# Will this change to a Trainium2 kernel pass its check?

The kernel runs 4 model parts in a row (aimv2, gmlpb, mamba370, rnnt) on the 8 cores of one Trainium2 chip. It is written with Tile and Bass and kept as a source tree under src/, which a build step joins into one file. The check builds it, runs it in the instruction-level simulator with the race detector on, and compares the outputs with a reference. The source before the change passes.

## The change

~~~diff
--- a/src/aimv2/dense.py
+++ b/src/aimv2/dense.py
@@ -60,7 +60,7 @@
         for _ in range(2):
             turned = turn.copy(nc.vector, k.dve)
         k.stream.issue("mwo01")
-        last = warm(k, k.bank[4], 8)
+        last = warm(k, k.bank[4], 18)
         finished(k, ["wposT", "bank0", "bank1"], turned, (k.pe, last))
         finished(k, "bank2", (k.act, done[2]), (k.pe, last))
 
--- a/src/aimv2/project.py
+++ b/src/aimv2/project.py
@@ -1,6 +1,7 @@
 from src.common.dims import ABC, ACT, ALU, D, F32
 from src.common.flips import flip, flip_out
 from src.common.norms import rstd
+from src.common.section import finished
 def project(k):
     nc, pe, dve = k.nc, k.pe, k.dve
     x0, x1 = k["x1_0"], k["x1_1"]
@@ -47,6 +48,7 @@
     act.hold(nc.vector, ready)
     c = dve(nc.vector.scalar_tensor_tensor(h1[:], x1[:], st[:, 5:6], k["gm_1"][:], ALU.mult, ALU.mult))
     dve.hold(nc.tensor, c)
+    finished(k, ["xo_0", "xo_1", "gm_0", "gm_1"], (dve, c))
     view, c = flip(k, k.bank[0], h1[:], 128, 4)
     pe.hold(nc.vector, c)
     for n in range(2):
--- a/src/common/exchange.py
+++ b/src/common/exchange.py
@@ -1,11 +1,9 @@
 def send(k, *moves):
     with k.tc.collective(replica_groups=[list(range(8))], shared_outs=[m[0] for m in moves], sems=len(moves)) as cc:
-        counts = []
         for sem, (out, src, pattern) in zip(cc.sems, moves):
             pattern, *sizes = pattern.split(";")
             how = "rearrange" if "S" in pattern.split("->")[0] else "repeat"
             sizes = {name: int(n) for name, n in (s.split("=") for s in sizes)}
-            counts.append(cc.remote_dma_broadcast_einops(out, src, remote_sem=sem, sizes=sizes or None, **{how: pattern}))
-        for sem, count, (out, _, _) in zip(cc.sems, counts, moves):
+            count = cc.remote_dma_broadcast_einops(out, src, remote_sem=sem, sizes=sizes or None, **{how: pattern})
             cc.wait_inc(sem, count, acquire=[out])
 
--- a/src/common/kit.py
+++ b/src/common/kit.py
@@ -17,10 +17,11 @@
         self.arena = Arena(tc.nc)
         self.bank = Banks(self)
         self.plan = {n: p for plan in plans for n, p in plan.items()}
-        self.kept, self.used, self.loose = {}, None, set()
+        self.kept, self.used = {}, None
         self.pe, self.act, self.dve, self.pool = self.engine_lanes = [Lane(tc, n) for n in ("pe", "act", "dve", "pool")]
         self.io = [Lane(tc, f"io{i}") for i in range(11)]
         self.lanes = [*self.engine_lanes, *self.io]
+        self.loose = set(self.io)
     def place(self, name, offset, shape, dtype=BF16):
         t = self.kept[name] = self.arena.place(name, offset, shape, dtype)
         if self.used is not None:
--- a/src/common/outputs.py
+++ b/src/common/outputs.py
@@ -1,25 +1,29 @@
 from src.common import exchange
 from src.common.dims import A, AB, ABC, BF16, CORES, D, SEQ
+def on_first(k):
+    return k.tc.If(k.nc.sync.partition_id() == 0)
 def gather(k, *sources):
     out = [k.nc.dram_tensor(name, [CORES, *t.shape], BF16) for name, t in sources]
     exchange.send(k, *[(g[:], t, "R p f -> S R p f") for g, (_, t) in zip(out, sources)])
     return out
 def store(k, out, g, rows):
     start = k.nc.sync.dma_start
-    start(out=out[0:480, :].rearrange("(i c j) f -> c i (j f)", c=CORES, j=SEQ), in_=g[:, 0:A, :].rearrange("c (i j) f -> c i (j f)", j=SEQ))
-    if rows >= AB:
+    with on_first(k):
+        start(out=out[0:480, :].rearrange("(i c j) f -> c i (j f)", c=CORES, j=SEQ), in_=g[:, 0:A, :].rearrange("c (i j) f -> c i (j f)", j=SEQ))
         start(out=out[480:512, :].rearrange("(c r) f -> c r f", c=8), in_=g[:, A:AB, :])
-    if rows >= ABC:
-        start(out=out[512:768, :].rearrange("(c r) f -> c r f", c=8), in_=g[:, AB:ABC, :])
+        if rows == ABC:
+            start(out=out[512:768, :].rearrange("(c r) f -> c r f", c=8), in_=g[:, AB:ABC, :])
 def gather_halves(k, y3):
     out = [k.nc.dram_tensor(f"y3_{h}", [CORES, 32, 512], BF16) for h in range(2)]
     exchange.send(k, *[(g[:], y3[:, h, :], "R (j t) f -> S R t (j f);j=4") for h, g in enumerate(out)])
     return out
 def store_halves(k, out, halves):
-    for h, g in enumerate(halves):
-        rows = out[240 * h:240 * h + 240, :].rearrange("(i c j) f -> c i (j f)", c=CORES, j=SEQ)
-        k.nc.sync.dma_start(out=rows, in_=g[:, 0:30, :].rearrange("c (i j) f -> c i (j f)", j=SEQ))
+    with on_first(k):
+        for h, g in enumerate(halves):
+            rows = out[240 * h:240 * h + 240, :].rearrange("(i c j) f -> c i (j f)", c=CORES, j=SEQ)
+            k.nc.sync.dma_start(out=rows, in_=g[:, 0:30, :].rearrange("c (i j) f -> c i (j f)", j=SEQ))
 def store_last(k, out, g):
-    for n in range(2):
-        k.nc.sync.dma_start(out=out[768:1280, 512 * n:512 * n + 512].rearrange("(c r) f -> c r f", c=8), in_=g[:, D * n:D * n + D, :])
+    with on_first(k):
+        for n in range(2):
+            k.nc.sync.dma_start(out=out[768:1280, 512 * n:512 * n + 512].rearrange("(c r) f -> c r f", c=8), in_=g[:, D * n:D * n + D, :])
 
--- a/src/gmlpb/dense_out.py
+++ b/src/gmlpb/dense_out.py
@@ -21,7 +21,8 @@
         pe.hold(nc.vector, c)
         c = dve(nc.vector.tensor_tensor(y[:], k.bank[5][0:ABC, :], k["y0_0"][:, 0:512], ALU.add))
         finished(k, "y1", (dve, c))
+        warm(k, k.bank[4], 8)
         finished(k, "send4", (dve, norm_in(k, c, k.bank[6])))
-        warm(k, k.bank[4], 8)
+        warm(k, k.bank[4], 18)
         tap_diagonals(k)
 
--- a/src/gmlpb/spatial.py
+++ b/src/gmlpb/spatial.py
@@ -21,5 +21,5 @@
         finished(k, "send3", copied[2], copied[3])
         for b in range(4):
             finished(k, f"bank{b}", (pe, pe.n), copied[b])
-        warm(k, k.bank[4], 8)
+        warm(k, k.bank[4], 12)
 
--- a/src/mamba370/link.py
+++ b/src/mamba370/link.py
@@ -32,9 +32,11 @@
     for a in (0, 2, 1, 3):
         bank, at = places[a]
         pe.hold(nc.vector, counts[3] if a == 1 else counts[a])
-        if a < 3:
-            lo, n = BEHIND[a]
-            dve(nc.vector.tensor_copy(k["gto"][:, lo:lo + n], bank[:, at + 128:at + 128 + n]))
         last = dve(nc.vector.tensor_tensor(k["gtd"][:, a, :], bank[:, at:at + 128], k["causal"][:], ALU.mult))
-    return last
+    dve.hold(nc.scalar, last)
+    for a in range(3):
+        bank, at = places[a]
+        lo, n = BEHIND[a]
+        copied = act(nc.scalar.copy(k["gto"][:, lo:lo + n], bank[:, at + 128:at + 128 + n]))
+    return last, copied
 
--- a/src/mamba370/mix.py
+++ b/src/mamba370/mix.py
@@ -4,7 +4,7 @@
 class Mix:
     def __init__(self, k, banks, acc):
         self.k, self.ring, self.acc = k, Ring(banks), acc
-        self.scaled, self.read, self.exp, self.freed, self.out = {}, {}, {}, 0, {}
+        self.scaled, self.read, self.exp, self.joined = {}, {}, {}, {}
     def spread(self, h, ready):
         k, nc = self.k, self.k.nc
         bank = self.ring.take(nc.tensor)
@@ -12,7 +12,7 @@
         c = k.pe(nc.tensor.matmul(bank[:], k["identf"][0:4, h:h + 1].to_broadcast([4, 128]), k["run"][:], start=True, stop=True))
         self.scaled[h] = (bank, c)
     def fade(self, h):
-        k, nc, rc = self.k, self.k.nc, self.k["runc"]
+        k, nc, rc, i = self.k, self.k.nc, self.k["runc"], h % 2
         bank, c = self.scaled[h]
         k.pe.hold(nc.vector, c)
         if h:
@@ -21,36 +21,38 @@
             last = nc.vector.tensor_scalar(k["dg"][:, a, :], bank[:, 128 * a:128 * a + 128], rc[:, a, h:h + 1], 0.0, ALU.add, ALU.min)
         n = k.dve(last)
         k.pe.hold(nc.scalar, c)
-        k.dve.hold(nc.scalar, n)
-        diag = k.act(nc.scalar.activation(k["fdd"][:], k["dg"][:], ACT.Exp))
+        k.dve.hold(nc.scalar, max(n, self.joined.get(h - 2, 0)))
+        diag = k.act(nc.scalar.activation(k[f"fdd{i}"][:], k["dg"][:], ACT.Exp))
         for a, (lo, cols) in enumerate(BEHIND):
-            last = nc.scalar.activation(k["fdo"][:, lo:lo + cols], bank[:, 128 * a + 128:512], ACT.Exp, bias=rc[:, a, h:h + 1])
+            last = nc.scalar.activation(k[f"fdo{i}"][:, lo:lo + cols], bank[:, 128 * a + 128:512], ACT.Exp, bias=rc[:, a, h:h + 1])
         self.exp[h] = (diag, k.act(last))
         self.ring.give((k.act, self.exp[h][1]))
-        i = h % 2
-        k.act.hold(nc.vector, diag)
+    def join(self, h):
+        k, nc, i = self.k, self.k.nc, h % 2
+        k.act.hold(nc.vector, self.exp[h][1])
         if h > 1:
             k.pe.hold(nc.vector, self.read[h - 2])
-        k.dve(nc.vector.tensor_tensor(k[f"ltd{i}"][:], k["fdd"][:], k["gtd"][:], ALU.mult))
-        k.act.hold(nc.vector, self.exp[h][1])
-        self.freed = k.dve(nc.vector.tensor_tensor(k[f"lto{i}"][:], k["fdo"][:], k["gto"][:], ALU.mult))
+        k.dve(nc.vector.tensor_tensor(k[f"ltd{i}"][:], k[f"fdd{i}"][:], k["gtd"][:], ALU.mult))
+        self.joined[h] = k.dve(nc.vector.tensor_tensor(k[f"lto{i}"][:], k[f"fdo{i}"][:], k["gto"][:], ALU.mult))
     def product(self, h, ready):
         k, nc, i = self.k, self.k.nc, h % 2
         out = self.acc[h // 2][HEAD * i:HEAD * i + HEAD, :]
-        k.dve.hold(nc.tensor, max(self.freed, ready))
+        k.dve.hold(nc.tensor, max(self.joined[h], ready))
         for a in range(4):
             last = nc.tensor.matmul(out[:, 128 * a:128 * a + 128], k["vd"][:, a, h, :], k[f"ltd{i}"][:, a, :], start=a == 0, stop=False, skip_group_check=True)
             if a < 3:
                 lo, cols = BEHIND[a]
                 last = nc.tensor.matmul(out[:, 128 * a + 128:512], k["vd"][:, a, h, :], k[f"lto{i}"][:, lo:lo + cols], start=False, stop=a == 2, skip_group_check=True)
         self.read[h] = k.pe(last)
-    def finish(self, f):
+    def finish(self, f, engine, lane):
         k, nc, mix, send, zs = self.k, self.k.nc, self.k["mix"], self.k["send5"], self.k["zs"]
         k.pe.hold(nc.vector, self.read[2 * f + 1])
-        k.dve(nc.vector.scalar_tensor_tensor(mix[:], k["u"][:, f, :], k["skip"][:, f:f + 1], self.acc[f][:], ALU.mult, ALU.add))
-        k.dve.hold(nc.vector)
+        if f:
+            k.pool.hold(nc.vector)
+        c = k.dve(nc.vector.scalar_tensor_tensor(mix[:], k["u"][:, f, :], k["skip"][:, f:f + 1], self.acc[f][:], ALU.mult, ALU.add))
+        k.dve.hold(engine, c)
         view = lambda t: t.rearrange("p (i c j) -> p c i j", i=STEPS, c=CORES)
-        k.dve(nc.vector.tensor_tensor(send[:, :, f, 0:A].rearrange("p c (i j) -> p c i j", i=STEPS), view(mix[:, 0:480]), view(zs[:, f, 0:480]), ALU.mult))
+        lane(engine.tensor_tensor(send[:, :, f, 0:A].rearrange("p c (i j) -> p c i j", i=STEPS), view(mix[:, 0:480]), view(zs[:, f, 0:480]), ALU.mult))
         view = lambda t: t.rearrange("p (c j) -> p c j", c=CORES)
-        return k.dve(nc.vector.tensor_tensor(send[:, :, f, A:AB], view(mix[:, 480:512]), view(zs[:, f, 480:512]), ALU.mult))
+        return lane(engine.tensor_tensor(send[:, :, f, A:AB], view(mix[:, 480:512]), view(zs[:, f, 480:512]), ALU.mult))
 
--- a/src/mamba370/plan.py
+++ b/src/mamba370/plan.py
@@ -24,8 +24,10 @@
     "vd": (W + 52096, [128, 4, 4, 64], BF16),
     "gtd": (W + 54144, [128, 4, 128], BF16),
     "gto": (W + 55168, [128, 768], BF16),
-    "fdd": (W + 56704, [128, 4, 128], BF16),
-    "fdo": (W + 57728, [128, 768], BF16),
+    "fdd0": (W + 56704, [128, 4, 128], BF16),
+    "fdo0": (W + 57728, [128, 768], BF16),
+    "fdo1": (W + 16896, [128, 768], BF16),
+    "fdd1": (W + 18432, [128, 4, 128], BF16),
     "dg": (W + 59264, [128, 4, 128], F32),
     **{f"ltd{i}": (W + 61312 + 1024 * i, [128, 4, 128], BF16) for i in range(2)},
     **{f"lto{i}": (W + (63360 if i == 0 else 8192), [128, 768], BF16) for i in range(2)},
--- a/src/mamba370/sequence.py
+++ b/src/mamba370/sequence.py
@@ -1,5 +1,4 @@
-from src.aimv2.down import down_first, down_rest
-from src.common.feed import Feed
+from src.common.feed import warm
 from src.common.section import finished, section
 from src.mamba370 import link
 from src.mamba370.mix import Mix
@@ -13,41 +12,46 @@
             lane.hold(nc.tensor, c)
         ran = steps(k, p, k.bank[0])
         k.pe.hold(nc.sync)
-        k.stream.issue("rwo")
+        k.stream.issue("mwo10")
         nc.scalar.preload_act_table_set(EXP)
         p.tile(2, nc.scalar, k.act)
         p.tile(3, nc.vector, k.dve)
         p.tile(0, nc.scalar, k.act)
         p.conv(2)
-        cols = link.columns(k, ran, k.bank[0])
         p.tile(1, nc.scalar, k.act)
         p.conv(3)
+        link.columns(k, ran, k.bank[0])
         mix = Mix(k, k.bank[5:7], None)
         mix.spread(0, ran)
+        mix.fade(0)
         p.conv(0)
+        got, copied = link.links(k, p.u[3], [k.bank[1], k.bank[2], k.bank[0]])
         p.conv(1)
-        got = link.links(k, p.u[3], [k.bank[1], k.bank[2], k.bank[0]])
+        mix.spread(1, ran)
+        mix.fade(1)
         vd = link.values(k, p.u[1], k.bank[7])
+        mix.join(0)
         mix.acc = k.bank[3:5]
+        k.dve.hold(nc.tensor, got)
+        k.act.hold(nc.tensor, copied)
+        p.gate(0, k.bank[1])
         k.dve.hold(nc.tensor, p.u[1])
-        mix.fade(0)
-        mix.spread(1, ran)
-        k.dve.hold(nc.tensor, got)
-        p.gate(0, k.bank[1])
+        mix.product(0, vd)
+        mix.spread(2, ran)
+        mix.join(1)
         p.gate(1, k.bank[2])
         k.stream.release("wf", k.pe, k.pe.n)
-        feed = Feed(down_first(k, 1, k.bank[7], 2), down_rest(k, k.bank[0]))
-        k.dve.hold(nc.tensor)
-        feed.take(3)
-        for h in range(4):
-            mix.product(h, vd)
-            feed.take(4)
-            if h < 3:
-                mix.fade(h + 1)
-                if h < 2:
-                    mix.spread(h + 2, ran)
-            if h % 2:
-                end = mix.finish(h // 2)
-        finished(k, "send5", (k.dve, end))
-        feed.drain()
+        mix.fade(2)
+        mix.product(1, vd)
+        mix.spread(3, ran)
+        first = mix.finish(0, nc.gpsimd, k.pool)
+        mix.join(2)
+        mix.fade(3)
+        mix.product(2, vd)
+        mix.join(3)
+        mix.product(3, vd)
+        end = mix.finish(1, nc.vector, k.dve)
+        finished(k, "send5", (k.dve, end), (k.pool, first))
+        k.stream.issue("mwo11")
+        warm(k, k.bank[0], 14)
 
--- a/src/rnnt/last.py
+++ b/src/rnnt/last.py
@@ -1,4 +1,5 @@
-from src.common.dims import SIGMOID, LN_EXP
+from src.aimv2.down import down_first, down_rest
+from src.common.dims import LN_EXP, SIGMOID
 from src.common.feed import Feed
 from src.common.section import finished, section
 from src.mamba370 import own
@@ -10,7 +11,6 @@
     nc = k.nc
     with section(k, "last"):
         rows = biases(k, k.io[2])
-        k.stream.issue("rdn1")
         padded = k.pool(nc.gpsimd.memset(k["trC"][:], 0.0))
         nc.scalar.preload_act_table_set(LN_EXP)
         gained, squared = own.gains_out(k)
@@ -20,13 +20,17 @@
         nc.scalar.preload_act_table_set(SIGMOID)
         first.drain()
         ready = k.dve.n
+        k.stream.issue("mwo11")
         k.io[2].hold(nc.tensor, rows)
         ready = drive(k, ready)
         k.io[2].hold(nc.vector, rows)
         k.pool.hold(nc.vector, padded)
-        rest = Feed(own.w_out(k, 1, gained, lambda: None, k.bank[1]))
+        k.stream.issue("rup0")
+        k.stream.issue("rdn0")
+        rest = Feed(own.w_out(k, 1, gained, lambda: None, k.bank[1]), down_first(k, 1, k.bank[7], 2), down_rest(k, k.bank[0]))
         end = loop(k, ready, rest)
         rest.drain()
+        k.stream.issue("rdn1")
         nc.scalar.preload_act_table_set(LN_EXP)
         end = mlp(k, end)
         finished(k, "y3", (k.dve, end))
--- a/src/rnnt/loop.py
+++ b/src/rnnt/loop.py
@@ -41,7 +41,7 @@
             act(nc.scalar.activation((rg if bank is a else zg)[:], bank[:, 128:256] if bank is a else bank[:, 0:128], ACT.Sigmoid))
         if i + 1 < STEPS:
             drive_part(k, i + 1)
-        feed.take()
+        feed.take(3)
         act.hold(nc.vector, act.n - 1)
         dve(nc.vector.tensor_tensor(rn[:], rg[:], a[:, 0:128], ALU.mult))
         dve.hold(nc.vector)
--- a/src/rnnt/plan.py
+++ b/src/rnnt/plan.py
@@ -3,22 +3,22 @@
 from src.rnnt.config import DIM, GATES
 PLAN = {
     "rrow": (W + 16896, [1, GATES], BF16),
-    "rxT": (W, [128, 4, A], BF16),
-    "drive": (W + 512, [A, 3, DIM], BF16),
-    "trT": (W + 3584, [128, STEPS + 1, 128], BF16),
-    "state0": (W + 28672, [128, 128], F32),
-    "state1": (W + 29184, [128, 128], F32),
-    "hb": (W + 29696, [128, 128], BF16),
-    **{n: (W + 29952 + 512 * i, [128, 128], F32) for i, n in enumerate(("rg", "zg", "ng", "rn", "rn2", "zh", "omz", "nt"))},
-    "trC": (W + 34048, [128, 4, 64], BF16),
+    "rxT": (W + 41760, [128, 4, A], BF16),
+    "drive": (W + 42272, [A, 3, DIM], BF16),
+    "trT": (W + 45344, [128, STEPS + 1, 128], BF16),
+    "state0": (W + 48160, [128, 128], F32),
+    "state1": (W + 48672, [128, 128], F32),
+    "hb": (W + 49184, [128, 128], BF16),
+    **{n: (W + 49440 + 512 * i, [128, 128], F32) for i, n in enumerate(("rg", "zg", "ng", "rn", "rn2", "zh", "omz", "nt"))},
+    "trC": (W + 53536, [128, 4, 64], BF16),
     "bo": (W + 19968, [128, 128], BF16),
     "bmd": (W + 20224, [128, 128], BF16),
-    "x3": (W + 34560, [128, 2, 128], F32),
-    "rhn": (W + 35584, [128, 2, 128], BF16),
-    "rhT": (W + 36096, [128, 4, 64], BF16),
-    "rtmp": (W + 36608, [128, 4, 64], F32),
-    "rhid": (W + 37632, [128, 16, 64], BF16),
-    "y3": (W + 39680, [128, 2, 128], BF16),
-    "rstats": (W + 40192, [128, 24], F32),
+    "x3": (W + 54048, [128, 2, 128], F32),
+    "rhn": (W + 55072, [128, 2, 128], BF16),
+    "rhT": (W + 55584, [128, 4, 64], BF16),
+    "rtmp": (W + 56096, [128, 4, 64], F32),
+    "rhid": (W + 57120, [128, 16, 64], BF16),
+    "y3": (W + 59168, [128, 2, 128], BF16),
+    "rstats": (W + 59680, [128, 24], F32),
 }
 
--- a/src/schedule.py
+++ b/src/schedule.py
@@ -12,7 +12,7 @@
 from src.rnnt.last import last
 from src.rnnt import loads as rnnt_loads
 LOADS = [*gmlpb_loads.POSITION, *aimv2_loads.FIRST, *mamba_loads.W_IN, *aimv2_loads.DOWN[0], *gmlpb_loads.W_IN, *gmlpb_loads.W_OUT,
-         *aimv2_loads.DOWN[1], *mamba_loads.W_OUT[0], *rnnt_loads.GATES, *rnnt_loads.DENSE[:2], *mamba_loads.W_OUT[1], *rnnt_loads.DENSE[2:]]
+         *aimv2_loads.DOWN[1], *mamba_loads.W_OUT[0], *rnnt_loads.GATES, *mamba_loads.W_OUT[1], *rnnt_loads.DENSE]
 SLOT = [*range(14), 0,
         1, 2, 3,
         4, 5, 6,
@@ -20,7 +20,8 @@
         12, 13, 0,
         1, 2,
         7, 8, 9, 10,
-        11, 3, 4, 5, 6, 12, 13]
+        11, 3,
+        7, 8, 1, 2, 11]
 def run(k):
     outs = k.outs
     consts.build(k)
@@ -35,14 +36,15 @@
     exchange.send(k, (k["recv3"][:], k["send3"][:], "R f S q t -> S f R q t"))
     dense_out(k)
     exchange.send(k, (k["recv4"][:], k["send4"][:], "R p q l -> S p R q l"))
+    y1, = outputs.gather(k, ("y1_all", k["y1"][:]))
     sequence(k)
     exchange.send(k, (k["recv5"][:], k["send5"][:], "R p S f l -> S p R f l"))
     last(k)
-    first, rest, y1 = outputs.gather(k, ("y0_first", k["y0_0"][:]), ("y0_rest", k["y0_1"][:]), ("y1_all", k["y1"][:]))
-    outputs.store(k, outs[0], first, ABC)
-    outputs.store_last(k, outs[0], rest)
     outputs.store(k, outs[1], y1, ABC)
     y2, = outputs.gather(k, ("y2_all", k["y2"][:]))
     outputs.store(k, outs[2], y2, AB)
+    first, rest = outputs.gather(k, ("y0_first", k["y0_0"][:]), ("y0_rest", k["y0_1"][:]))
+    outputs.store(k, outs[0], first, ABC)
+    outputs.store_last(k, outs[0], rest)
     outputs.store_halves(k, outs[3], outputs.gather_halves(k, k["y3"]))
 
~~~

## Review

The change moves loads, slots, exchange order and rnnt tiles. This first listing asks which files make up src/ and where the lanes and the section bookkeeping are likely placed.

~~~text
$ wc -l src/*
    1 src/NAME
   67 src/aimv2/attend.py
   80 src/aimv2/attention.py
   12 src/aimv2/config.py
   65 src/aimv2/dense.py
   32 src/aimv2/down.py
   42 src/aimv2/gate_up.py
   31 src/aimv2/loads.py
   62 src/aimv2/norm.py
   46 src/aimv2/plan.py
   54 src/aimv2/project.py
   38 src/aimv2/qkv.py
   37 src/aimv2/scores.py
  206 src/build.py
   19 src/common/arena.py
   33 src/common/consts.py
   10 src/common/dims.py
   10 src/common/exchange.py
   23 src/common/feed.py
   15 src/common/flips.py
   34 src/common/kit.py
   31 src/common/lanes.py
   17 src/common/norms.py
   24 src/common/outputs.py
   20 src/common/section.py
   44 src/common/stream.py
   45 src/common/vectors.py
    2 src/gmlpb/config.py
   76 src/gmlpb/dense_in.py
   26 src/gmlpb/dense_out.py
   34 src/gmlpb/loads.py
   23 src/gmlpb/plan.py
   30 src/gmlpb/position.py
   24 src/gmlpb/spatial.py
   26 src/main.py
    3 src/mamba370/config.py
   39 src/mamba370/link.py
   13 src/mamba370/loads.py
   55 src/mamba370/mix.py
   45 src/mamba370/own.py
   38 src/mamba370/plan.py
   66 src/mamba370/project.py
   52 src/mamba370/sequence.py
   23 src/mamba370/weights.py
    2 src/rnnt/config.py
   23 src/rnnt/drive.py
   32 src/rnnt/last.py
   24 src/rnnt/loads.py
   62 src/rnnt/loop.py
   97 src/rnnt/mlp.py
   23 src/rnnt/plan.py
   47 src/schedule.py
 1983 total
~~~

The listing gave src/common/section.py 20 lines. This look asks what section and finished do.

~~~text
$ grep -rnE . src/common/section.py
1:from contextlib import contextmanager
2:@contextmanager
3:def section(k, name):
4:    for lane in k.lanes:
5:        lane.restart()
6:    k.stream.restart()
7:    k.used, k.early, done = {}, {}, {}
8:    with k.tc.tile_critical(name=name, done=done):
9:        yield
10:        ends = [(lane, lane.n) for lane in k.lanes if lane.n and lane not in k.loose]
11:        for tensor_name, tensor in k.used.items():
12:            for lane, count in k.early.get(tensor_name, ends):
13:                done.setdefault((lane.sem, count), []).append(tensor[:])
14:        for lane in k.lanes:
15:            if lane.n:
16:                done.setdefault((lane.sem, lane.n), [])
17:    k.used = None
18:def finished(k, names, *at):
19:    for n in [names] if isinstance(names, str) else names:
20:        k.early[n] = at
~~~

The listing gave src/common/lanes.py 31 lines. This look asks how a lane counts, and what hold with no count waits for.

~~~text
$ cat -n src/common/lanes.py | sed -n '1,31p'
1	class Lane:
2	    def __init__(self, tc, name):
3	        self.sem, self.n, self.seen = tc.alloc_semaphore(name), 0, {}
4	    def restart(self):
5	        self.n, self.seen = 0, {}
6	    def __call__(self, inst, by=1):
7	        inst.then_inc(self.sem, by)
8	        self.n += by
9	        return self.n
10	    def dma(self, inst):
11	        return self(inst, 16)
12	    def hold(self, engine, count=None):
13	        count = self.n if count is None else count
14	        if count > self.seen.get(engine.engine, 0):
15	            engine.wait_ge(self.sem, count)
16	            self.seen[engine.engine] = count
17	class Ring:
18	    def __init__(self, items):
19	        self.items, self.turn = list(items), -1
20	        self.credit = [None] * len(self.items)
21	    def restart(self):
22	        self.credit = [None] * len(self.items)
23	    def take(self, *engines):
24	        self.turn += 1
25	        credit = self.credit[self.turn % len(self.items)]
26	        for lane, count in credit or ():
27	            for engine in engines:
28	                lane.hold(engine, count)
29	        return self.items[self.turn % len(self.items)]
30	    def give(self, *credit, back=0):
31	        self.credit[(self.turn - back) % len(self.items)] = credit
~~~

The moved rnnt tiles start at W+41760, and the down feed moves into the last section. This look asks where the aimv2 tiles for the down feed lie.

~~~text
$ cat -n src/aimv2/plan.py | sed -n '1,46p'
1	from src.aimv2.config import DIM, T
2	from src.common.arena import EXTRA, RECV
3	from src.common.arena import WORK as W
4	from src.common.dims import ABC, BF16, D, F32, OWN
5	XT, XN, PT = 5, 4, 8
6	PLAN = {
7	    "hT": (W, [128, 8, T], BF16),
8	    "wqkv": (W + 20480, [128, 8, 3, 128], BF16),
9	    "qT": (W + 26624, [128, T], BF16),
10	    "kT": (W + 29184, [128, T], BF16),
11	    "v": (W + 31744, [128, 10, 132], BF16),
12	    "garows": (W + 34400, [8, 128], BF16),
13	    "ga": (W + 34400 + 256, [128, 8], F32),
14	    "stats1": (W + 34688, [128, 2, 16], F32),
15	    "junk0": (W + 34816, [128, DIM], BF16),
16	    "junk1": (W + 36864, [128, DIM], BF16),
17	    **{f"xn{i}": (W + 38912 + 2048 * i, [128, DIM], BF16) for i in range(XN)},
18	    **{f"xt{i}": (W + 47104 + 2048 * i, [128, DIM], BF16) for i in range(XT)},
19	    **{f"pT{i}": (W + 38912 + 1024 * i, [128, 512], BF16) for i in range(PT)},
20	    "diag": (W + 47104, [128, 4, 128], BF16),
21	    "nmb0": (W + 48128, [128, 512], BF16),
22	    "nmb1": (W + 49152, [128, 512], BF16),
23	    "mixn": (W + 50176, [128, 4, 128], BF16),
24	    "send1a": (W + 57344, [128, 8, ABC], BF16),
25	    "send1b": (EXTRA + 6144, [128, 8, D], BF16),
26	    "mx": (W + 53760, [128, 10, 4], F32),
27	    "nm": (W + 53920, [128, 10], F32),
28	    "rinv": (W + 53984, [128, 12], F32),
29	    "recv1a": (RECV, [128, 8, ABC], BF16),
30	    "recv1b": (RECV + 1536, [128, 8, D], BF16),
31	    "x1_0": (W, [ABC, DIM], F32),
32	    "x1_1": (W + 4096, [128, 512], F32),
33	    "h2_0": (W + 6144, [ABC, DIM], BF16),
34	    "h2_1": (W + 8192, [128, 512], BF16),
35	    "h2T": (W + 9216, [128, 8, OWN], BF16),
36	    "y0_0": (W + 12352, [ABC, DIM], BF16),
37	    "y0_1": (W + 14400, [128, 512], BF16),
38	    "stats2": (W + 15424, [128, 16], F32),
39	    "hid": (W + 32768, [128, 22, OWN], BF16),
40	    "sg0": (W + 39808, [128, 3, OWN], BF16),
41	    "sg1": (W + 40768, [128, 3, OWN], BF16),
42	    "xo_0": (W + 59136, [ABC, DIM], BF16),
43	    "xo_1": (W + 61184, [128, 512], BF16),
44	    "gm_0": (W + 62208, [ABC, DIM], BF16),
45	    "gm_1": (W + 64256, [128, 512], BF16),
46	}
~~~

By the plan x1_0 and x1_1 fill W to W+6144 and hid W+32768 to W+39808, which the moved rnnt tiles at W+41760 and above leave alone. The next hazard is the reordered sequence of fades, gates and links. This look asks which banks, lanes and tiles the projector p uses in tile, conv and gate.

~~~text
$ cat -n src/mamba370/project.py | sed -n '1,66p'
1	from src.common.dims import A, AB, ACT, ALU, CORES, STEPS
2	from src.common.lanes import Ring
3	from src.mamba370.config import DT, T, VAL, Z
4	def in_order(k):
5	    nc, recv, hT = k.nc, k["recv4"], k["mhT"]
6	    k.pool(nc.gpsimd.memset(k["pre"][:, :, 0:4], 0.0))
7	    ready = []
8	    for t, (engine, lane) in enumerate(((nc.vector, k.dve), (nc.scalar, k.act), (nc.vector, k.dve), (nc.gpsimd, k.pool))):
9	        copy = engine.copy if engine is nc.scalar else engine.tensor_copy
10	        ready.append((lane, lane(copy(hT[:, t, 0:480].rearrange("p (i c j) -> p i c j", i=STEPS, c=CORES), recv[:, :, t, 0:A].rearrange("p c (i j) -> p i c j", i=STEPS)))))
11	    ready.append((k.dve, k.dve(nc.vector.tensor_copy(hT[:, :, 480:512].rearrange("p k (c j) -> p k c j", c=CORES), recv[:, :, :, A:AB].rearrange("p c k j -> p k c j")))))
12	    return ready
13	class Project:
14	    def __init__(self, k, banks, conv_banks):
15	        self.k, self.ring, self.conv_ring, self.evac, self.turned = k, Ring(banks), Ring(conv_banks), {}, 0
16	        self.u, self.last = {}, {}
17	    def dense(self, bank, lo, m):
18	        k = self.k
19	        for kt in range(4):
20	            last = k.nc.tensor.matmul(bank[0:m, :], k["wf"][:, kt, lo:lo + m], k["mhT"][:, kt, :], start=kt == 0, stop=kt == 3)
21	        return k.pe(last)
22	    def tile(self, f, engine, lane):
23	        k, bank = self.k, self.ring.take(self.k.nc.tensor)
24	        c = self.dense(bank, VAL + 128 * f, 128)
25	        k.pe.hold(engine, c)
26	        copy = engine.copy if engine is k.nc.scalar else engine.tensor_copy
27	        n = lane(copy(k["pre"][:, f, 4:516], bank[:]))
28	        self.ring.give((lane, n))
29	        self.evac[f] = (lane, n)
30	    def conv(self, f):
31	        k, nc, bank = self.k, self.k.nc, self.conv_ring.take(self.k.nc.tensor)
32	        lane, n = self.evac[f]
33	        lane.hold(nc.tensor, n)
34	        for j in range(4):
35	            last = nc.tensor.matmul(bank[:], k["dtap"][:, 4 * f + j, :], k["pre"][:, f, 1 + j:513 + j], start=j == 0, stop=j == 3)
36	        self.u[f] = self.silu(k["u"][:, f, :], bank, k.pe(last))
37	        self.conv_ring.give((k.dve, self.u[f]))
38	    def gate(self, f, bank):
39	        c = self.dense(bank, Z + 128 * f, 128)
40	        return self.silu(self.k["zs"][:, f, :], bank, c)
41	    def silu(self, out, bank, ready):
42	        k, th = self.k, self.k[f"th{self.turned % 2}"]
43	        k.pe.hold(k.nc.scalar, ready)
44	        k.dve.hold(k.nc.scalar, self.last.get(self.turned % 2, 0))
45	        c = k.act(k.nc.scalar.activation(th[:], bank[:], ACT.Tanh))
46	        k.act.hold(k.nc.vector, c)
47	        self.last[self.turned % 2] = n = k.dve(k.nc.vector.scalar_tensor_tensor(out, th[:], 1.0, bank[:], ALU.add, ALU.mult))
48	        self.turned += 1
49	        return n
50	def steps(k, project, bank):
51	    nc, act, dve, pe = k.nc, k.act, k.dve, k.pe
52	    hf, xb, ab, dt, run = (k[n] for n in ("hf", "xb", "ab", "dt", "run"))
53	    pe.hold(nc.vector, project.dense(bank, DT, 4))
54	    c = dve(nc.vector.tensor_scalar(xb[:], bank[0:4, :], hf[:, 0:1], None, ALU.add))
55	    dve.hold(nc.scalar, c)
56	    act(nc.scalar.activation(ab[:], xb[:], ACT.Abs))
57	    act.hold(nc.scalar)
58	    act(nc.scalar.activation(ab[:], ab[:], ACT.Exp, scale=-1.0))
59	    act.hold(nc.scalar)
60	    c = act(nc.scalar.activation(ab[:], ab[:], ACT.Ln, bias=1.0))
61	    act.hold(nc.vector, c)
62	    dve(nc.vector.scalar_tensor_tensor(dt[:], xb[:], 0.0, ab[:], ALU.max, ALU.add))
63	    dve.hold(nc.vector)
64	    dve(nc.vector.tensor_scalar(xb[:], dt[:], hf[:, 1:2], -1.0, ALU.mult, ALU.mult))
65	    dve.hold(nc.vector)
66	    return dve(nc.vector.tensor_tensor_scan(run[:], k["ones"][0:4, 0:1].to_broadcast([4, T]), xb[:], 0.0, ALU.mult, ALU.add))
~~~

Project showed gate uses wf and mhT, conv dtap and pre, and silu pairs act and dve on th0 and th1. This look asks how the old sequence.py sets p, its banks and the start of the section.

~~~text
$ cat -n src/mamba370/sequence.py | sed -n '1,40p'
1	from src.aimv2.down import down_first, down_rest
2	from src.common.feed import Feed
3	from src.common.section import finished, section
4	from src.mamba370 import link
5	from src.mamba370.mix import Mix
6	from src.mamba370.project import Project, in_order, steps
7	EXP = "exp_and_others"
8	def sequence(k):
9	    nc = k.nc
10	    with section(k, "mamba_sequence"):
11	        p = Project(k, k.bank[1:3], k.bank[3:5])
12	        for lane, c in in_order(k):
13	            lane.hold(nc.tensor, c)
14	        ran = steps(k, p, k.bank[0])
15	        k.pe.hold(nc.sync)
16	        k.stream.issue("rwo")
17	        nc.scalar.preload_act_table_set(EXP)
18	        p.tile(2, nc.scalar, k.act)
19	        p.tile(3, nc.vector, k.dve)
20	        p.tile(0, nc.scalar, k.act)
21	        p.conv(2)
22	        cols = link.columns(k, ran, k.bank[0])
23	        p.tile(1, nc.scalar, k.act)
24	        p.conv(3)
25	        mix = Mix(k, k.bank[5:7], None)
26	        mix.spread(0, ran)
27	        p.conv(0)
28	        p.conv(1)
29	        got = link.links(k, p.u[3], [k.bank[1], k.bank[2], k.bank[0]])
30	        vd = link.values(k, p.u[1], k.bank[7])
31	        mix.acc = k.bank[3:5]
32	        k.dve.hold(nc.tensor, p.u[1])
33	        mix.fade(0)
34	        mix.spread(1, ran)
35	        k.dve.hold(nc.tensor, got)
36	        p.gate(0, k.bank[1])
37	        p.gate(1, k.bank[2])
38	        k.stream.release("wf", k.pe, k.pe.n)
39	        feed = Feed(down_first(k, 1, k.bank[7], 2), down_rest(k, k.bank[0]))
40	        k.dve.hold(nc.tensor)
~~~

Sequence uses banks 1 and 2 for tiles, 3 and 4 for conv, 5 and 6 for mix, and bank 0 for steps and columns. This look asks how link.py's columns, links and values order their readers and writers of banks 0, 1, 2, 7 and runc.

~~~text
$ cat -n src/mamba370/link.py | sed -n '1,39p'
1	from src.common.dims import ALU, BF16
2	from src.mamba370.config import BEHIND, T
3	def columns(k, ready, bank):
4	    nc, pe, dve = k.nc, k.pe, k.dve
5	    dve.hold(nc.tensor, ready)
6	    for r in range(4):
7	        for i, src in enumerate(("run", "dt")):
8	            last = nc.tensor.transpose(bank[:, 16 * i + 4 * r:16 * i + 4 * r + 4], k[src][:, 128 * r:128 * r + 128], k["identf"][0:4, 0:4])
9	    pe.hold(nc.vector, pe(last))
10	    dve(nc.vector.tensor_scalar(k["runc"][:], bank[:, 0:16].rearrange("p (r h) -> p r h", r=4), -1.0, None, ALU.mult))
11	    return dve(nc.vector.tensor_copy(k["dtc"][:], bank[:, 16:32].rearrange("p (r h) -> p r h", r=4)))
12	def values(k, ready, bank):
13	    nc, pe, dve = k.nc, k.pe, k.dve
14	    dve.hold(nc.tensor, ready)
15	    ps = bank[:].bitcast(BF16)
16	    for r in range(4):
17	        for f in range(2):
18	            last = nc.tensor.transpose(ps[:, 256 * r + 128 * f:256 * r + 128 * f + 128], k["u"][:, f, 128 * r:128 * r + 128], k["ident"][:])
19	    pe.hold(nc.vector, pe(last))
20	    dve.hold(nc.vector)
21	    dt = k["dtc"][:].rearrange("p r h -> p (r h)").unsqueeze(2).to_broadcast([128, 16, 64])
22	    return dve(nc.vector.tensor_tensor(k["vd"][:].rearrange("p r h e -> p (r h) e"), ps.rearrange("p (g e) -> p g e", e=64), dt, ALU.mult))
23	def links(k, ready, banks):
24	    nc, pe, dve, act = k.nc, k.pe, k.dve, k.act
25	    dve.hold(nc.tensor, ready)
26	    places = ((banks[0], 0), (banks[1], 0), (banks[2], 0), (banks[1], 384))
27	    counts = {}
28	    for a in (0, 2, 1, 3):
29	        bank, at = places[a]
30	        t0 = 128 * a
31	        counts[a] = pe(nc.tensor.matmul(bank[:, at:at + T - t0], k["u"][:, 2, t0:t0 + 128], k["u"][:, 3, t0:T], start=True, stop=True))
32	    for a in (0, 2, 1, 3):
33	        bank, at = places[a]
34	        pe.hold(nc.vector, counts[3] if a == 1 else counts[a])
35	        if a < 3:
36	            lo, n = BEHIND[a]
37	            dve(nc.vector.tensor_copy(k["gto"][:, lo:lo + n], bank[:, at + 128:at + 128 + n]))
38	        last = dve(nc.vector.tensor_tensor(k["gtd"][:, a, :], bank[:, at:at + 128], k["causal"][:], ALU.mult))
39	    return last
~~~

Beside link.py, the old mix.py is needed for the guards of fade, whose reads of runc and dg move ahead. This look asks what the old fade held before reading runc and before writing dg.

~~~text
$ cat -n src/mamba370/mix.py | sed -n '1,36p'
1	from src.common.dims import A, AB, ACT, ALU, CORES, STEPS
2	from src.common.lanes import Ring
3	from src.mamba370.config import BEHIND, HEAD
4	class Mix:
5	    def __init__(self, k, banks, acc):
6	        self.k, self.ring, self.acc = k, Ring(banks), acc
7	        self.scaled, self.read, self.exp, self.freed, self.out = {}, {}, {}, 0, {}
8	    def spread(self, h, ready):
9	        k, nc = self.k, self.k.nc
10	        bank = self.ring.take(nc.tensor)
11	        k.dve.hold(nc.tensor, ready)
12	        c = k.pe(nc.tensor.matmul(bank[:], k["identf"][0:4, h:h + 1].to_broadcast([4, 128]), k["run"][:], start=True, stop=True))
13	        self.scaled[h] = (bank, c)
14	    def fade(self, h):
15	        k, nc, rc = self.k, self.k.nc, self.k["runc"]
16	        bank, c = self.scaled[h]
17	        k.pe.hold(nc.vector, c)
18	        if h:
19	            k.act.hold(nc.vector, self.exp[h - 1][0])
20	        for a in range(4):
21	            last = nc.vector.tensor_scalar(k["dg"][:, a, :], bank[:, 128 * a:128 * a + 128], rc[:, a, h:h + 1], 0.0, ALU.add, ALU.min)
22	        n = k.dve(last)
23	        k.pe.hold(nc.scalar, c)
24	        k.dve.hold(nc.scalar, n)
25	        diag = k.act(nc.scalar.activation(k["fdd"][:], k["dg"][:], ACT.Exp))
26	        for a, (lo, cols) in enumerate(BEHIND):
27	            last = nc.scalar.activation(k["fdo"][:, lo:lo + cols], bank[:, 128 * a + 128:512], ACT.Exp, bias=rc[:, a, h:h + 1])
28	        self.exp[h] = (diag, k.act(last))
29	        self.ring.give((k.act, self.exp[h][1]))
30	        i = h % 2
31	        k.act.hold(nc.vector, diag)
32	        if h > 1:
33	            k.pe.hold(nc.vector, self.read[h - 2])
34	        k.dve(nc.vector.tensor_tensor(k[f"ltd{i}"][:], k["fdd"][:], k["gtd"][:], ALU.mult))
35	        k.act.hold(nc.vector, self.exp[h][1])
36	        self.freed = k.dve(nc.vector.tensor_tensor(k[f"lto{i}"][:], k["fdo"][:], k["gto"][:], ALU.mult))
~~~

Links line 31 writes bank 0 behind a hold on u[3] alone, while columns lines 10 and 11 read bank 0 on dve; the change puts columns after conv(3), so u[3] no longer counts past those reads. This look asks how the docs say the race detector judges order.

~~~text
$ grep -rnE '[Rr]ace (detect|condition)|race_detect|happens.before|vector clock|same.engine|pipelin.*(engine|hazard)' docs
(library or docs, not printed)
~~~

That search pointed to memories/02-psum.md lines 189 and 206, the second of which says that the race detector reports accesses of two engines to the same bank and quadrant that nothing orders, even if the bytes differ, and engines/02-vector-engine.md lines 313 to 354. Bank 0 weighs most. This look asks how tc.If is defined.

~~~text
$ grep -rnE 'def If\b|tc\.If\(|partition_id\(\)|If.*(collective|tile_critical)' docs/trainium-docs/programming-models/02-tile.md
(library or docs, not printed)
~~~

The search pointed to programming-models/02-tile.md line 102, where If takes a register comparison, so the form exists. This look asks which limits that page sets on such a branch.

~~~text
$ cat -n docs/trainium-docs/programming-models/02-tile.md | sed -n '92,140p'
(library or docs, not printed)
~~~

Lines 92 to 140 said that between the instructions of a section body no waits come from Tile, also where both run on one engine, and that the contents of an If block are scheduled as one unit. An order on bank 0 between columns and links has to come from the kernel's own waits. Fade(0) also reads runc on dve right after columns writes it there. This look asks whether the vector page orders a write and a following read of one engine without a semaphore.

~~~text
$ cat -n docs/trainium-docs/engines/02-vector-engine.md | sed -n '322,358p'
(library or docs, not printed)
~~~

Bank 0 and runc stay open as races. Feed.py, drive.py, mlp.py, config.py and rstd were not opened. Does the check report bank 0 or runc?

## Verdict

1. The change moves link.columns behind conv(3), fade(0) ahead of links, and links ahead of conv(1). Between the instructions of a tile_critical body no waits come from Tile.
2. Bank 0: columns (link.py 10 and 11) reads bank 0 on dve. links (line 31, a=2) writes bank 0 on PE after line 25 holds u[3]. Before, columns preceded conv(3), so count u[3] covered both reads. Now u[3] is counted before them. PE between them waits on u[2] through the conv ring and on act evacuation evac[0], both earlier; the hold on ran adds no wait, as PE has already waited on the later dve count evac[3]. Nothing orders the write after the reads: race.
3. runc: fade(0) (mix.py 21) reads runc on dve as pointer scalar after link.py 10 wrote it on dve. Before, values line 20 held dve; now that hold comes later. Likely a second race.
4. Bank 2: tile(1)'s act copy precedes conv(3)'s Tanh, so u[3] covers it. gto: conv(1)'s hold on act covers the copies before join(0).
5. Memory: moved rnnt tiles start at W+41760, above hid, which ends at W+39808, and x1.
6. Open, weighing less: feed.py, drive.py, mlp.py and partition_id inside If were not read.

Forecast: data race.

## The check

~~~text
tile_stack_aimv2_gmlpb_mamba370_rnnt.py: 50 modules, 1850 lines
E   concourse.bass_interp.WorkerRaceCondition: Worker process crashed during simulation: 1 (exit code 1), 2 (exit code 1), 3 (exit code 1), 4 (exit code 1), 5 (exit code 1), 6 (exit code 1), 7 (exit code 1), 8 (exit code 1)
E   Worker 1 raised bass_rust.RaceCondition: Single-core race (core 0)
E   READ(timed_kernel/runc_2411) without proper synchronization with prior op WRITE(timed_kernel/runc_2411) which is DVE instruction #206, but this READ is only synchronized with DVE instructions through #203.
E   Prior Instruction I-2412 : DVE TensorScalarPtr wait:S[pe]>=157 out=[dt.float32@timed_kernel/runc_2411_set:[[16, 128], [1, 16]]] in=[dt.float32@bank0_set:[[512, 128], [1, 16]], -1] op0=AluOpType.mult reverse0=False op1=AluOpType.bypass reverse1=False apply_transpose=False is_tensor_scalar_addr=False is_scalar_tensor_tensor=False is_tensor_tensor_scan=False negate_second_output=False  update:S[dve]++1 layer=timed_kernel
E   Current Instruction I-2418 : DVE TensorScalarPtr wait:S[pe]>=158 out=[dt.float32@timed_kernel/dg_2417_set:[[512, 128], [1, 128]]] in=[dt.float32@bank5_set:[[512, 128], [1, 128]], dt.float32@timed_kernel/runc_2411_set:[[16, 128], [1, 1]], 0] op0=AluOpType.add reverse0=False op1=AluOpType.min reverse1=False apply_transpose=False is_tensor_scalar_addr=False is_scalar_tensor_tensor=False is_tensor_tensor_scan=False negate_second_output=False  layer=timed_kernel
E   Prior WRITE AP: PhysicalAccessPattern(ap=[[16, 128], [1, 16]], offset=0, dtype=dt.float32, dynamic_ap_info=None, memref='timed_kernel/runc_2411', memsetref='timed_kernel/runc_2411_set', shape_register=None, bass_ap=None)
E   Current READ AP: PhysicalAccessPattern(ap=[[16, 128], [1, 1]], offset=0, dtype=dt.float32, dynamic_ap_info=None, memref='timed_kernel/runc_2411', memsetref='timed_kernel/runc_2411_set', shape_register=None, bass_ap=None)
E   Shadow view of prior WRITE:1713
E   Shadow view of current READ:1717
E   Prior Instruction Traceback:
E     File "test_sim_stack_aimv2_gmlpb_mamba370_rnnt.py", line 1161, in test_tile_stack_aimv2_gmlpb_mamba370_rnnt
E       _rtest()
E     File "test_sim_stack_aimv2_gmlpb_mamba370_rnnt.py", line 867, in test_tile_stack_aimv2_gmlpb_mamba370_rnnt
E       _ret = tile_stack_aimv2_gmlpb_mamba370_rnnt_kernel(tc, ins, outs)
E     File "src/main.py:26, in tile_stack_aimv2_gmlpb_mamba370_rnnt_kernel
E       schedule__run(k)
E     File "src/schedule.py:40, in schedule__run
E       mamba370_sequence__sequence(k)
E     File "src/mamba370/sequence.py:23, in mamba370_sequence__sequence
E       mamba370_link__columns(k, ran, k.bank[0])
E     File "src/mamba370/link.py:10, in mamba370_link__columns
E       dve(nc.vector.tensor_scalar(k["runc"][:], bank[:, 0:16].rearrange("p (r h) -> p r h", r=4), -1.0, None, common_dims__ALU.mult))
E   Current Instruction Traceback:
E     File "test_sim_stack_aimv2_gmlpb_mamba370_rnnt.py", line 1161, in test_tile_stack_aimv2_gmlpb_mamba370_rnnt
E       _rtest()
E     File "test_sim_stack_aimv2_gmlpb_mamba370_rnnt.py", line 867, in test_tile_stack_aimv2_gmlpb_mamba370_rnnt
E       _ret = tile_stack_aimv2_gmlpb_mamba370_rnnt_kernel(tc, ins, outs)
E     File "src/main.py:26, in tile_stack_aimv2_gmlpb_mamba370_rnnt_kernel
E       schedule__run(k)
E     File "src/schedule.py:40, in schedule__run
E       mamba370_sequence__sequence(k)
E     File "src/mamba370/sequence.py:26, in mamba370_sequence__sequence
E       mix.fade(0)
E     File "src/mamba370/mix.py:21, in fade
E       last = nc.vector.tensor_scalar(k["dg"][:, a, :], bank[:, 128 * a:128 * a + 128], rc[:, a, h:h + 1], 0.0, common_dims__ALU.add, common_dims__ALU.min)
E   caused by RuntimeError: in instruction I-2418: OpDebugInfo(OpDebugInfoData { op_name: None, tensorizer_id: None, filename: Some("tile_stack_aimv2_gmlpb_mamba370_rnnt.py"), lineno: Some(1272), bass_funcname: Some("mamba370_mix__Mix.fade"), kernel_name: Some("test_tile_stack_aimv2_gmlpb_mamba370_rnnt:timed_kernel"), 
E   (The other workers' errors are in this exception's `raised`, and on stderr.)
1 failed
~~~

## Finding the cause

The check reported runc, read by fade(0) at mix.py 21 after link.py 10, with dve synchronised through instruction 203 while the write is 206. This look asks which lines of the changed sequence.py stand between columns, fade(0) and links.

~~~text
$ cat -n src/mamba370/sequence.py | sed -n '8,56p'
8	    nc = k.nc
9	    with section(k, "mamba_sequence"):
10	        p = Project(k, k.bank[1:3], k.bank[3:5])
11	        for lane, c in in_order(k):
12	            lane.hold(nc.tensor, c)
13	        ran = steps(k, p, k.bank[0])
14	        k.pe.hold(nc.sync)
15	        k.stream.issue("mwo10")
16	        nc.scalar.preload_act_table_set(EXP)
17	        p.tile(2, nc.scalar, k.act)
18	        p.tile(3, nc.vector, k.dve)
19	        p.tile(0, nc.scalar, k.act)
20	        p.conv(2)
21	        p.tile(1, nc.scalar, k.act)
22	        p.conv(3)
23	        link.columns(k, ran, k.bank[0])
24	        mix = Mix(k, k.bank[5:7], None)
25	        mix.spread(0, ran)
26	        mix.fade(0)
27	        p.conv(0)
28	        got, copied = link.links(k, p.u[3], [k.bank[1], k.bank[2], k.bank[0]])
29	        p.conv(1)
30	        mix.spread(1, ran)
31	        mix.fade(1)
32	        vd = link.values(k, p.u[1], k.bank[7])
33	        mix.join(0)
34	        mix.acc = k.bank[3:5]
35	        k.dve.hold(nc.tensor, got)
36	        k.act.hold(nc.tensor, copied)
37	        p.gate(0, k.bank[1])
38	        k.dve.hold(nc.tensor, p.u[1])
39	        mix.product(0, vd)
40	        mix.spread(2, ran)
41	        mix.join(1)
42	        p.gate(1, k.bank[2])
43	        k.stream.release("wf", k.pe, k.pe.n)
44	        mix.fade(2)
45	        mix.product(1, vd)
46	        mix.spread(3, ran)
47	        first = mix.finish(0, nc.gpsimd, k.pool)
48	        mix.join(2)
49	        mix.fade(3)
50	        mix.product(2, vd)
51	        mix.join(3)
52	        mix.product(3, vd)
53	        end = mix.finish(1, nc.vector, k.dve)
54	        finished(k, "send5", (k.dve, end), (k.pool, first))
55	        k.stream.issue("mwo11")
56	        warm(k, k.bank[0], 14)
~~~

The lines showed columns at 23, fade(0) at 26 and links at 28, and neither vector before fade(0) nor tensor before links waits on its dve counts. Does a hold on that count, for vector before fade(0) and for tensor at links, let the run pass?

The message names runc: dve at mix.py 21 in fade(0) reads it as pointer scalar with dve known only through instruction 203, while link.py 10 in columns wrote it as instruction 206. In fade, vector holds only the pe count of spread(0), and PE had waited on no dve count past that write. Before, values stood ahead of fade(0), and its dve.hold(nc.vector) at link.py 20 covered runc. The change set this off by placing mix.fade(0) at sequence.py 26, ahead of values. The change also put columns (line 23) behind conv(3), so links at line 28, which waits for u[3], no longer covers the dve reads of bank 0 in columns before PE writes that bank.

~~~diff
--- a/src/mamba370/sequence.py
+++ b/src/mamba370/sequence.py
@@ -20,12 +20,13 @@
         p.conv(2)
         p.tile(1, nc.scalar, k.act)
         p.conv(3)
-        link.columns(k, ran, k.bank[0])
+        cols = link.columns(k, ran, k.bank[0])
         mix = Mix(k, k.bank[5:7], None)
         mix.spread(0, ran)
+        k.dve.hold(nc.vector, cols)
         mix.fade(0)
         p.conv(0)
-        got, copied = link.links(k, p.u[3], [k.bank[1], k.bank[2], k.bank[0]])
+        got, copied = link.links(k, max(p.u[3], cols), [k.bank[1], k.bank[2], k.bank[0]])
         p.conv(1)
         mix.spread(1, ran)
         mix.fade(1)
~~~

The runc report should go, since vector waits for the last dve count of columns before fade(0), and bank 0 is covered because PE waits for the same count before links. The check likely passes; files not opened, such as drive.py and mlp.py, could still hold another fault.

~~~text
tile_stack_aimv2_gmlpb_mamba370_rnnt.py: 50 modules, 1851 lines
Relative error of output 0 in the simulator: 3.386e-03
Relative error of output 1 in the simulator: 5.303e-03
Relative error of output 2 in the simulator: 7.127e-03
Relative error of output 3 in the simulator: 8.397e-03
1 passed
~~~

The fix was run again with one part left out at a time (lines of the changed kernel):
- src/mamba370/sequence.py:23: needed; without it: E   NameError: name 'cols' is not defined
- src/mamba370/sequence.py:26: needed; without it: E   concourse.bass_interp.WorkerRaceCondition: Worker process crashed during simulation: 1 (exit code 1), 2 (exit code 1), 3 (exit code 1), 4 (exit code 1), 5 (exit code 1), 6 (exit code 1), 7 (exit c
- src/mamba370/sequence.py:28: needed; without it: E   concourse.bass_interp.WorkerRaceCondition: Worker process crashed during simulation: 1 (exit code 1), 2 (exit code 1), 3 (exit code 1), 4 (exit code 1), 5 (exit code 1), 6 (exit code 1), 7 (exit c

## Why

In src/mamba370/sequence.py the change put mix.fade(0) right after link.columns and spread(0), so vector had no wait reaching the write of runc in columns before fade(0) read it, both on dve. Before, link.values, with its dve.hold(nc.vector), stood between them. The run reported a RaceCondition on runc: write #206, read synchronized through #203. Columns also moved behind conv(3), so the count u[3], on which PE waits in links, no longer covers the dve reads of bank 0. With holds on cols at both places the check passed; leaving out either gave a WorkerRaceCondition, but those shortened messages name no tile, so bank 0 rests on the source lines. In these runs fade(0) held where vector had first waited for a dve count that included the write of runc, and raced where it had not.

Read before the verdict: src/common/lanes.py:1-31, src/aimv2/plan.py:1-46, src/mamba370/project.py:1-66, src/mamba370/sequence.py:1-40, src/mamba370/link.py:1-39, src/mamba370/mix.py:1-36, docs/trainium-docs/programming-models/02-tile.md:92-140, docs/trainium-docs/engines/02-vector-engine.md:322-358.
